# Will this change to a Trainium2 kernel pass its check?

The kernel runs 3 model parts in a row (lintf, moonenc, read2) on the 8 cores of one Trainium2 chip. It is written with Tile and Bass and kept as a source tree under src/, which a build step joins into one file. The check builds it, runs it in the instruction-level simulator with the race detector on, and compares the outputs with a reference. The source before the change passes.

## The change

~~~diff
--- a/src/lintf/norm1.py
+++ b/src/lintf/norm1.py
@@ -8,7 +8,7 @@
     for n in ("g_a", "b_a", "b_q", "b_k"):
         pool.wait_ge(K.ring[N["l." + n] % RING], 16 * (N["l." + n] // RING + 1))
     pool.tensor_copy(c.cols[:, : C.EARLY], c.raw[:, : C.EARLY]).then_inc(M.po1, 1)
-    pool.wait_ge(M.po1, 3)
+    pool.wait_ge(M.po1, 4)
     b = c.cols[:, C.B_QK : C.B_QK + 2]
     pool.tensor_scalar(c.cols[:, C.NEG_B : C.NEG_B + 2], b, -1.0, None, OP.mult).then_inc(M.po1, 1)
     pool.tensor_scalar(c.cols[:, C.B_ONE : C.B_ONE + 2], b, 1.0, None, OP.add).then_inc(M.po1, 1)
@@ -27,11 +27,11 @@
         dve.tensor_scalar(var, var, C.EPS, None, OP.add).then_inc(M.dv1, 1)
         pool.wait_ge(M.dv1, 4 * i + 3)
         norm.inverse(pool, rstd, var, K.c.half[:]).then_inc(M.po1, 1)
-        if i == 1:
+        if i == 2:
             vectors(K)
         if i < 5:
             stats(K, i + 1)
-        dve.wait_ge(M.po1, i + 1 if i < 2 else i + 4)
+        dve.wait_ge(M.po1, i + 1 if i < 3 else i + 4)
         if i < 3:
             norm.minus(dve, L.nmr[:, i : i + 1], mean, rstd).then_inc(M.dv1, 1)
             act.wait_ge(M.dv1, 4 * i + 5)
@@ -59,7 +59,7 @@
     return K.l.hT[:, j, g * C.HALF : (g + 1) * C.HALF], src, c[:, C.G_A + j : C.G_A + j + 1], c[:, C.B_A + j : C.B_A + j + 1]
 def out_act(K, g, blocks):
     act, M = K.act, K.lm
-    act.wait_ge(M.po1, 3)
+    act.wait_ge(M.po1, 4)
     act.wait_ge(M.pe1, 3 if g == 0 else 9)
     for j in blocks:
         dst, src, gain, bias = block(K, g, j)
--- a/src/lintf/program.py
+++ b/src/lintf/program.py
@@ -58,12 +58,12 @@
     for i in (2, 3):
         mlp.down(K, i)
     mlp.send(K, 1)
-    mlp.bias(K)
-    mlp.total(K, 0)
     for i in (4, 5):
         mlp.down(K, i)
         mlp.send(K, i - 2)
     K.act.preload_act_table(AF.Exp)
+    mlp.bias(K)
+    mlp.total(K, 0)
     fill.window(K, WINDOWS[0])
     for p in (1, 2, 3):
         mlp.total(K, p)
--- a/src/lintf/project.py
+++ b/src/lintf/project.py
@@ -36,7 +36,7 @@
             last.then_inc(M.pe1, 1)
 def elu_act(K, g):
     act, L, M, c = K.act, K.l, K.lm, K.c.cols
-    act.wait_ge(M.po1, 5)
+    act.wait_ge(M.po1, 6)
     for n in range(2):
         act.wait_ge(M.pe1, 4 + n if g == 0 else 10 + n)
         if g == 1:
--- a/src/read2/mlp.py
+++ b/src/read2/mlp.py
@@ -76,13 +76,15 @@
     pool.wait_ge(T.dv, 10)
     pool.wait_ge(T.ac, 3)
     exchange.scatter(pool, R.ptA[:], R.part[:], T.land_pt, T.sent, "R (S r) c -> S (R r) c", r=C.OWN)
+def residual(K):
+    R, z = K.r, K.pairs[0][: C.OWN, :, : C.HALF]
+    pe, one, cut = K.pe, K.c.ident[: C.OWN, : C.OWN], C.WIDE - C.HALF
+    mm.chain(pe, z[:, 0, :], [(one, R.y[:, : C.HALF])], stop=False)
+    mm.chain(pe, z[:, 1, :cut], [(one, R.y[:, C.HALF :])], stop=False)
+    mm.chain(pe, z[:, 1, cut:], [(one, R.y[:, : C.EXTRA])], start=False, stop=False)
 def total(K):
     pe, dve, pool, R, T = K.pe, K.dve, K.pool, K.r, K.rm
     z = K.pairs[0][: C.OWN, :, : C.HALF]
-    one, cut = K.c.ident[: C.OWN, : C.OWN], C.WIDE - C.HALF
-    mm.chain(pe, z[:, 0, :], [(one, R.y[:, : C.HALF])], stop=False)
-    mm.chain(pe, z[:, 1, :cut], [(one, R.y[:, C.HALF :])], stop=False)
-    mm.chain(pe, z[:, 1, cut:], [(one, R.y[:, : C.EXTRA])], start=False, stop=False)
     pe.wait_ge(T.land_pt, 16)
     for n in range(2):
         mm.chain(pe, z[:, n, :], [(K.c.pick[:, 80 : 80 + C.OWN], R.ptA[:, n * C.HALF : (n + 1) * C.HALF])], start=False).then_inc(T.pe, 1)
--- a/src/read2/program.py
+++ b/src/read2/program.py
@@ -1,14 +1,21 @@
+from src.common import banks, warm
 from src.read2 import combine, fill, mlp, readout
 from src.read2.config import WINDOWS
 def enter(K):
+    def spin(bank, count):
+        warm.spin(K.pe, K.c.ident, banks.bank(K.pairs, bank), count)
     K.dve.wait_ge(K.mm.dvC, 18)
     mlp.enter(K)
     fill.window(K, WINDOWS[7])
+    spin(5, 8)
     mlp.hidden(K)
     mlp.partial(K)
     fill.window(K, WINDOWS[8])
+    mlp.residual(K)
+    spin(3, 2)
     mlp.total(K)
     fill.window(K, WINDOWS[9])
+    spin(3, 8)
 def leave(K):
     readout.run(K)
     combine.mixer(K)
~~~

## Review

The diff moves vectors(K) in src/lintf/norm1.py from i == 1 to i == 2 and raises three waits on M.po1 from 3 to 4 and 5 to 6. The question for this file: in what order do all increments of po1 come, and which waits on po1 and dv1 stand in it?

~~~text
$ cat -n src/lintf/norm1.py | sed -n '1,80p'
1	from src.common import banks, mm, norm
2	from src.common.names import AF, OP
3	from src.common.stream import RING
4	from src.lintf import config as C
5	from src.order import N
6	def vectors(K):
7	    pool, c, M = K.pool, K.c, K.lm
8	    for n in ("g_a", "b_a", "b_q", "b_k"):
9	        pool.wait_ge(K.ring[N["l." + n] % RING], 16 * (N["l." + n] // RING + 1))
10	    pool.tensor_copy(c.cols[:, : C.EARLY], c.raw[:, : C.EARLY]).then_inc(M.po1, 1)
11	    pool.wait_ge(M.po1, 3)
12	    b = c.cols[:, C.B_QK : C.B_QK + 2]
13	    pool.tensor_scalar(c.cols[:, C.NEG_B : C.NEG_B + 2], b, -1.0, None, OP.mult).then_inc(M.po1, 1)
14	    pool.tensor_scalar(c.cols[:, C.B_ONE : C.B_ONE + 2], b, 1.0, None, OP.add).then_inc(M.po1, 1)
15	def stats(K, i):
16	    dve, L, M, n = K.dve, K.l, K.lm, N[f"l.x{i}"]
17	    dve.wait_ge(K.ring[n % RING], 16 * (n // RING + 1))
18	    norm.moments(dve, L.st[:, i % 2], L.x[:, i, :], C.D).then_inc(M.dv1, 1)
19	def rows(K):
20	    dve, pool, act, L, M = K.dve, K.pool, K.act, K.l, K.lm
21	    stats(K, 0)
22	    for i in range(C.TILES):
23	        mv, mean, var, rstd = L.mv[:, i], L.mv[:, i, 0:1], L.mv[:, i, 1:2], L.rstd[:, i : i + 1]
24	        dve.wait_ge(M.dv1, max(4 * i, 1))
25	        dve.bn_aggr(mv, L.st[:, i % 2]).then_inc(M.dv1, 1)
26	        dve.wait_ge(M.dv1, 4 * i + 2)
27	        dve.tensor_scalar(var, var, C.EPS, None, OP.add).then_inc(M.dv1, 1)
28	        pool.wait_ge(M.dv1, 4 * i + 3)
29	        norm.inverse(pool, rstd, var, K.c.half[:]).then_inc(M.po1, 1)
30	        if i == 1:
31	            vectors(K)
32	        if i < 5:
33	            stats(K, i + 1)
34	        dve.wait_ge(M.po1, i + 1 if i < 2 else i + 4)
35	        if i < 3:
36	            norm.minus(dve, L.nmr[:, i : i + 1], mean, rstd).then_inc(M.dv1, 1)
37	            act.wait_ge(M.dv1, 4 * i + 5)
38	            norm.center_act(act, L.xh[:, i, :], L.x[:, i, :], L.nmr[:, i : i + 1], rstd).then_inc(M.ac1, 1)
39	        else:
40	            dve.wait_ge(M.pe1, i - 2)
41	            norm.center(dve, L.xh[:, i % 3, :], L.x[:, i, :], mean, rstd).then_inc(M.dv1, 1)
42	def turns(K, tiles):
43	    pe, L, M = K.pe, K.l, K.lm
44	    for i in tiles:
45	        if i < 3:
46	            pe.wait_ge(M.ac1, i + 1)
47	        else:
48	            pe.wait_ge(M.dv1, min(4 * i + 5, 24))
49	        x = L.xh[:, i % 3, :].rearrange("p (c j) -> p j c", j=8)
50	        for b in range(4):
51	            if i == 3:
52	                pe.wait_ge(M.ac1, 2 * b + 5)
53	            out = banks.half(K.pairs, b)[:, :768].rearrange("p (j i c) -> p j i c", j=2, i=3)
54	            last = mm.turn(pe, K.c.ident, [(out[:, j, i % 3, :], x[:, 2 * b + j, :]) for j in range(2)])
55	        last.then_inc(M.pe1, 1)
56	def block(K, g, j):
57	    c = K.c.cols
58	    src = banks.half(K.pairs, j // 2)[:, (j % 2) * C.HALF : (j % 2 + 1) * C.HALF]
59	    return K.l.hT[:, j, g * C.HALF : (g + 1) * C.HALF], src, c[:, C.G_A + j : C.G_A + j + 1], c[:, C.B_A + j : C.B_A + j + 1]
60	def out_act(K, g, blocks):
61	    act, M = K.act, K.lm
62	    act.wait_ge(M.po1, 3)
63	    act.wait_ge(M.pe1, 3 if g == 0 else 9)
64	    for j in blocks:
65	        dst, src, gain, bias = block(K, g, j)
66	        act.activation(dst, src, AF.Identity, scale=gain, bias=bias).then_inc(M.ac1, 1)
67	def out_dve(K, g, blocks):
68	    dve, M = K.dve, K.lm
69	    dve.wait_ge(M.pe1, 9)
70	    for j in blocks:
71	        dst, src, gain, bias = block(K, g, j)
72	        dve.tensor_scalar(dst, src, gain, bias, OP.mult, OP.add).then_inc(M.dv1, 1)
~~~

Lines 10-34 give new po1 order: inverses of tiles 0 to 2 make 1 to 3, the copy 4, NEG_B and B_ONE 5 and 6, inverse of tile 3 makes 7, which line 34 awaits as i + 4. Hazards so far: another po1 reader with an old count, and the PE banks of warm.spin and residual. Which other lines in src/ use po1?

~~~text
$ grep -rnE '\bpo1\b|\.raw\b|NEG_B|B_ONE|warm\.spin|def spin' src
src/common/warm.py:2:def spin(pe, ident, bank, count):
src/common/consts.py:12:        self.raw = z.put("raw", [P, 64], BF)
src/moonenc/mlp.py:20:    warm.spin(pe, K.c.ident, banks.bank(K.pairs, 6), 1)
src/moonenc/mlp.py:34:    warm.spin(pe, K.c.ident, banks.bank(K.pairs, 6), 2)
src/moonenc/project.py:10:    pool.tensor_copy(c.cols[: C.KP, C.GAIN : C.GAIN + 16], c.raw[: C.KP, C.GAIN : C.GAIN + 16]).then_inc(M.vec, 1)
src/moonenc/loads.py:5:        return c.raw[: C.KP, at : at + 4], ins[name][l].rearrange("(p b) -> p b", b=4)
src/moonenc/attend.py:80:    def spin(count):
src/moonenc/attend.py:81:        warm.spin(K.pe, K.c.ident, banks.bank(K.pairs, 7), count)
src/moonenc/program.py:10:    def spin(bank, count):
src/moonenc/program.py:11:        warm.spin(K.pe, K.c.ident, banks.bank(K.pairs, bank), count)
src/read2/readout.py:33:    out = R.nm if g == 0 else R.raw
src/read2/readout.py:37:        dve.tensor_tensor(R.nm[:, g : g + 1], R.raw[:, g : g + 1], R.nm[:, g - 1 : g], OP.min).then_inc(T.mx, 1)
src/read2/plan.py:40:        self.raw = z.put("raw", [P, 8], F32)
src/lintf/norm1.py:10:    pool.tensor_copy(c.cols[:, : C.EARLY], c.raw[:, : C.EARLY]).then_inc(M.po1, 1)
src/lintf/norm1.py:11:    pool.wait_ge(M.po1, 3)
src/lintf/norm1.py:13:    pool.tensor_scalar(c.cols[:, C.NEG_B : C.NEG_B + 2], b, -1.0, None, OP.mult).then_inc(M.po1, 1)
src/lintf/norm1.py:14:    pool.tensor_scalar(c.cols[:, C.B_ONE : C.B_ONE + 2], b, 1.0, None, OP.add).then_inc(M.po1, 1)
src/lintf/norm1.py:29:        norm.inverse(pool, rstd, var, K.c.half[:]).then_inc(M.po1, 1)
src/lintf/norm1.py:34:        dve.wait_ge(M.po1, i + 1 if i < 2 else i + 4)
src/lintf/norm1.py:62:    act.wait_ge(M.po1, 3)
src/lintf/config.py:11:NEG_B, B_ONE = 54, 56
src/lintf/project.py:39:    act.wait_ge(M.po1, 5)
src/lintf/project.py:45:        act.activation(L.e[:, n, :], src, AF.Relu, scale=-1.0, bias=c[:, C.NEG_B + n : C.NEG_B + n + 1]).then_inc(M.ac1, 1)
src/lintf/project.py:55:        dve.scalar_tensor_tensor(out[:, at], src, c.cols[:, C.B_ONE + n : C.B_ONE + n + 1], L.e[:, n, :], OP.add, OP.max).then_inc(M.dv1, 1)
src/lintf/merge.py:10:    pool.tensor_copy(c.cols[:, C.G_M : C.B_UP + 4], c.raw[:, C.G_M : C.B_UP + 4]).then_inc(M.po3, 1)
src/lintf/plan.py:43:NAMES = ("pe1", "ac1", "dv1", "po1", "pe2", "ac2", "dv2", "pe3", "ac3", "dv3", "po3", "up", "hid", "dn", "pd", "pa", "sm", "bp", "bd", "ba", "bs", "y", "ready", "sent")
src/lintf/loads.py:5:    return c.raw[:, at : at + n], ins[name].rearrange("(p j) -> p j", p=P)
src/lintf/program.py:17:    def spin(bank, count):
src/lintf/program.py:18:        warm.spin(K.pe, K.c.ident, banks.bank(K.pairs, bank), count)
~~~

Lines 6-41 of src/lintf/norm1.py showed the po1 order; the diff also moves the residual matmuls of src/read2/mlp.py into a new function ahead of spin(3, 2). The question for this file: which waits stand before the identity matmuls on bank pair 0, and what wrote and read the banks that total uses?

~~~text
$ cat -n src/read2/mlp.py | sed -n '1,80p'
1	from src.common import banks, exchange, mm, norm
2	from src.common.names import AF, OP
3	from src.common.stream import RING
4	from src.read2 import config as C
5	from src.order import N
6	def wait_load(K, engine, name):
7	    n = N["r." + name]
8	    engine.wait_ge(K.ring[n % RING], 16 * (n // RING + 1))
9	def inverse_rms(K, first, second, dv0, po0, meanwhile=None):
10	    dve, pool, R, T = K.dve, K.pool, K.r, K.rm
11	    mean, var = R.mv[:, 0:1], R.mv[:, 1:2]
12	    norm.moments(dve, R.st[:, 0:1], first, first.shape[-1])
13	    norm.moments(dve, R.st[:, 1:2], second, second.shape[-1]).then_inc(T.dv, 1)
14	    dve.wait_ge(T.dv, dv0 + 1)
15	    dve.bn_aggr(R.mv[:], R.st[:]).then_inc(T.dv, 1)
16	    dve.wait_ge(T.dv, dv0 + 2)
17	    dve.scalar_tensor_tensor(R.ms[:], mean, mean, var, OP.mult, OP.add).then_inc(T.dv, 1)
18	    dve.wait_ge(T.dv, dv0 + 3)
19	    dve.tensor_scalar(R.ms[:], R.ms[:], C.EPS, None, OP.add).then_inc(T.dv, 1)
20	    pool.wait_ge(T.dv, dv0 + 4)
21	    norm.inverse(pool, R.rstd[:], R.ms[:], K.c.half[: C.OWN]).then_inc(T.po, 1)
22	    if meanwhile:
23	        meanwhile()
24	    dve.wait_ge(T.po, po0 + 1)
25	def enter(K):
26	    dve, pool, R, T = K.dve, K.pool, K.r, K.rm
27	    inverse_rms(K, R.y, R.y[:, : C.EXTRA], 0, 0)
28	    wait_load(K, dve, "g_m")
29	    dve.scalar_tensor_tensor(R.h1[:, : C.WIDE], R.y, R.rstd[:], R.gain[:, 0, : C.WIDE], OP.mult, OP.mult)
30	    dve.scalar_tensor_tensor(R.h1[:, C.WIDE :], R.y[:, : C.EXTRA], R.rstd[:], R.gain[:, 0, C.WIDE :], OP.mult, OP.mult).then_inc(T.dv, 1)
31	    pool.wait_ge(T.dv, 5)
32	    exchange.gather(pool, R.h1A[:], R.h1[:], T.land_h1, T.sent, "R r c -> S (R r) c")
33	def hidden(K):
34	    pe, act, dve, R, T = K.pe, K.act, K.dve, K.r, K.rm
35	    x = R.h1A[:].rearrange("p (c b) -> p b c", b=C.KB)
36	    pe.wait_ge(T.land_h1, 16)
37	    turned = [banks.half(K.pairs, n)[: C.KP, :384] for n in range(2)]
38	    for n in range(2):
39	        mm.turn(pe, K.c.ident, [(turned[n][:, b * 128 : (b + 1) * 128], x[:, 3 * n + b, :]) for b in range(3)]).then_inc(T.pe, 1)
40	    dve.wait_ge(T.pe, 1)
41	    dve.tensor_copy(R.hT[:, 0:3, :].rearrange("p b t -> p (b t)"), turned[0]).then_inc(T.dv, 1)
42	    act.wait_ge(T.pe, 2)
43	    act.activation(R.hT[:, 3:6, :].rearrange("p b t -> p (b t)"), turned[1], AF.Copy).then_inc(T.ac, 1)
44	    for n in ("gate", "up"):
45	        wait_load(K, pe, n)
46	    pe.wait_ge(T.dv, 6)
47	    pe.wait_ge(T.ac, 1)
48	    acc = banks.bank(K.pairs, 2)
49	    mm.chain(pe, acc[:, : 2 * C.HID], [(R.hT[:, b, :], R.gu[:, b, :]) for b in range(C.KB)]).then_inc(T.pe, 1)
50	    act.wait_ge(T.pe, 3)
51	    act.activation(R.th[:], acc[:, : C.HID], AF.Tanh, scale=0.5).then_inc(T.ac, 1)
52	    dve.wait_ge(T.ac, 2)
53	    dve.scalar_tensor_tensor(R.th[:], R.th[:], 1.0, acc[:, : C.HID], OP.add, OP.mult).then_inc(T.dv, 1)
54	    dve.wait_ge(T.dv, 7)
55	    dve.scalar_tensor_tensor(R.hid[:], R.th[:], 0.5, acc[:, C.HID : 2 * C.HID], OP.mult, OP.mult).then_inc(T.dv, 1)
56	def partial(K):
57	    pe, act, dve, pool, R, T = K.pe, K.act, K.dve, K.pool, K.r, K.rm
58	    out = banks.half(K.pairs, 3)[: C.KP, :256]
59	    hid = R.hid[:].rearrange("p (c m) -> p m c", m=2)
60	    pe.wait_ge(T.dv, 8)
61	    mm.turn(pe, K.c.ident, [(out[:, m * 128 : (m + 1) * 128], hid[:, m, :]) for m in range(2)]).then_inc(T.pe, 1)
62	    dve.wait_ge(T.pe, 4)
63	    dve.tensor_copy(R.hidT[:].rearrange("p m t -> p (m t)"), out).then_inc(T.dv, 1)
64	    wait_load(K, pe, "wd")
65	    pe.wait_ge(T.dv, 9)
66	    for n in range(2):
67	        at = slice(n * C.HALF, (n + 1) * C.HALF)
68	        acc = banks.bank(K.pairs, 4 + n)[:, : C.HALF]
69	        mm.chain(pe, acc, [(R.hidT[:, m, :], R.wd[:, m, at]) for m in range(2)]).then_inc(T.pe, 1)
70	        if n == 0:
71	            dve.wait_ge(T.pe, 5)
72	            dve.tensor_copy(R.part[:, at], acc).then_inc(T.dv, 1)
73	        else:
74	            act.wait_ge(T.pe, 6)
75	            act.activation(R.part[:, at], acc, AF.Copy).then_inc(T.ac, 1)
76	    pool.wait_ge(T.dv, 10)
77	    pool.wait_ge(T.ac, 3)
78	    exchange.scatter(pool, R.ptA[:], R.part[:], T.land_pt, T.sent, "R (S r) c -> S (R r) c", r=C.OWN)
79	def total(K):
80	    pe, dve, pool, R, T = K.pe, K.dve, K.pool, K.r, K.rm
~~~

The grep put raw also in src/moonenc/loads.py and src/lintf/merge.py, yet po1 readers only in src/lintf/norm1.py and project.py:39. Line 39 and diff's 6 agree. Lines 65 and 62-63 order bank 3 before its spin; bank 5 is open. In which lines do banks get assigned in src/, and where are the fill windows defined?

~~~text
$ grep -rnE 'banks\.(bank|half|pair)\(|pairs\[|WINDOWS =|fill\.window|def (window|bank|half)\b' src
src/common/banks.py:4:def bank(pairs, k):
src/common/banks.py:5:    return pairs[k // 2][:, k % 2, :]
src/common/banks.py:6:def half(pairs, k):
src/common/banks.py:7:    return pairs[k // 2][:, k % 2, :].bitcast(BF)
src/moonenc/mlp.py:15:    out = banks.half(K.pairs, 0)
src/moonenc/mlp.py:20:    warm.spin(pe, K.c.ident, banks.bank(K.pairs, 6), 1)
src/moonenc/mlp.py:22:    acc = banks.bank(K.pairs, 1)[: C.OWN, : C.D]
src/moonenc/mlp.py:34:    warm.spin(pe, K.c.ident, banks.bank(K.pairs, 6), 2)
src/moonenc/mlp.py:39:        acc = banks.bank(K.pairs, 4 + g)
src/moonenc/mlp.py:54:    acc = banks.bank(K.pairs, 0)[: C.OWN, : C.D]
src/moonenc/project.py:20:        mm.chain(pe, banks.bank(K.pairs, 2 + n)[: C.OWN, : C.D], [(M.hT[:, b, :], M.w[name][:, b, : C.D]) for b in range(C.KB)]).then_inc(T.peA, 1)
src/moonenc/project.py:24:    qk = K.pairs[1][: C.OWN, :, : C.D].rearrange("p t (h e) -> p t h e", e=C.E)
src/moonenc/project.py:28:    v = banks.bank(K.pairs, 4)[: C.OWN, : C.D].rearrange("p (h e) -> p h e", e=C.E)
src/moonenc/normed.py:22:        bank = banks.half(K.pairs, 2 * pair + n)
src/moonenc/normed.py:26:        bank = banks.half(K.pairs, 2 * pair + n)
src/moonenc/attend.py:8:    k0, k1, q = (banks.half(K.pairs, n)[:52] for n in (4, 5, 6))
src/moonenc/attend.py:29:        out = K.pairs[i % 2][:, n, :384]
src/moonenc/attend.py:34:    softmax.minus_max(K.dve, K.m.nm[:, i : i + 1], K.pairs[i % 2][:, :, :384]).then_inc(K.mm.mx, 1)
src/moonenc/attend.py:41:    softmax.exps(act, pr, K.pairs[i % 2][:, :, :384], M.nm[:, i : i + 1], M.rs[:, i : i + 1]).then_inc(T.ex, 1)
src/moonenc/attend.py:49:    out = banks.half(K.pairs, 4 + i % 2)
src/moonenc/attend.py:53:    T, src, dst = K.mm, banks.half(K.pairs, 4 + i % 2)[:, :768], K.m.pT[:, i % 2].rearrange("p t q -> p (t q)")
src/moonenc/attend.py:67:    out = banks.bank(K.pairs, 6)[:, i * 52 : (i + 1) * 52]
src/moonenc/attend.py:75:    out = banks.bank(K.pairs, 6)[:, :312].rearrange("p (i e) -> p i e", e=52)
src/moonenc/attend.py:81:        warm.spin(K.pe, K.c.ident, banks.bank(K.pairs, 7), count)
src/moonenc/program.py:11:        warm.spin(K.pe, K.c.ident, banks.bank(K.pairs, bank), count)
src/moonenc/program.py:23:            fill.window(K, WINDOWS[3])
src/moonenc/program.py:35:            fill.window(K, WINDOWS[4])
src/moonenc/program.py:41:        fill.window(K, WINDOWS[1 if l == 0 else 5])
src/moonenc/program.py:44:        mlp.merge(K, l, lambda: (fill.window(K, second), spin(6, 4)))
src/read2/config.py:6:_WINDOWS = (
src/read2/config.py:15:WINDOWS = [range(end - len(w), end) for w, end in zip(_WINDOWS, _ENDS)]
src/read2/readout.py:7:    a, b = (banks.half(K.pairs, n) for n in (2, 3))
src/read2/readout.py:23:    out = [K.pairs[g % 2][:, n, :] for n in range(2)]
src/read2/readout.py:34:    softmax.minus_max(dve, out[:, g : g + 1], K.pairs[g % 2][:]).then_inc(T.mx, 1)
src/read2/readout.py:44:    softmax.exps(act, pr, K.pairs[g % 2][:], R.nm[:, g : g + 1], R.gs[:, g : g + 1]).then_inc(T.ex, 1)
src/read2/readout.py:52:    out = banks.half(K.pairs, 4 + g % 2)
src/read2/readout.py:63:    out = K.pairs[3][:, :, : C.HALF]
src/read2/mlp.py:37:    turned = [banks.half(K.pairs, n)[: C.KP, :384] for n in range(2)]
src/read2/mlp.py:48:    acc = banks.bank(K.pairs, 2)
src/read2/mlp.py:58:    out = banks.half(K.pairs, 3)[: C.KP, :256]
(82 lines in all)
~~~

Lines 81 onward of total were not reached, and bank 5 of src/read2/program.py's spins still lacks its earlier reader. The diff also moves mlp.bias and mlp.total in src/lintf/program.py. Where are these functions defined, and which of their lines use the semaphores pd, bp, bd, ba, bs and dn listed at plan.py:43?

~~~text
$ grep -rnE 'def |M\.(pd|pa|sm|bp|bd|ba|bs|y|dn|hid|up|ready|sent)\b' src/lintf/mlp.py
7:def up(K, p):
16:            pe.wait_ge(M.hid, 2 * (g - 3) + 2)
22:        last.then_inc(M.up, 1)
23:        act.wait_ge(M.up, g + 1)
27:            act.activation(L.hid[:, m, i * P : (i + n) * P], src, AF.Gelu_apprx_tanh, bias=c[:, C.B_UP + m : C.B_UP + m + 1]).then_inc(M.hid, 1)
28:def down(K, i):
32:    pe.wait_ge(M.hid, 4 * (i // 2) + 4)
36:        pe.wait_ge(M.pd if i % 2 else M.pa, (i - 3) // 2 + 1)
38:    mm.chain(pe, acc, [(L.hid[:, m, i * P : (i + 1) * P], L.wd[:, m, : C.NEXT]) for m in range(4)]).then_inc(M.dn, 1)
40:        dve.wait_ge(M.dn, i + 1)
41:        dve.tensor_copy(L.part[:, i, : C.NEXT], acc).then_inc(M.pd, 1)
43:        act.wait_ge(M.dn, i + 1)
44:        act.activation(L.part[:, i, : C.NEXT], acc, AF.Copy).then_inc(M.pa, 1)
45:def send(K, p):
48:    pool.wait_ge(M.pd, (i + n + 1) // 2)
49:    pool.wait_ge(M.pa, (i + n) // 2)
51:    exchange.scatter(pool, dst, src, getattr(M, f"land_p{p}"), M.sent, "R (S r) i c -> S (R r) i c", r=16)
52:def bias(K):
59:def total(K, p):
67:        m.then_inc(M.sm, 1)
68:def result(K):
71:    dve.wait_ge(M.sm, 1)
72:    dve.tensor_tensor(L.y[:, : C.NEXT], banks.bank(K.pairs, 2)[:96, : C.NEXT], L.x2[:, : C.NEXT], OP.add).then_inc(M.y, 1)
~~~

The greps placed down, bias, total and result in src/lintf/mlp.py:28-72, and the list of banks was cut at 40 of 82 lines. The diff moves bias and total(K, 0) behind down(4), down(5) and their sends. Which bank does each of these write, and does total accumulate in a bank that down overwrites or reads?

~~~text
$ cat -n src/lintf/mlp.py | sed -n '1,75p'
1	from src.common import banks, exchange, mm
2	from src.common.names import AF, OP, P
3	from src.common.stream import RING
4	from src.lintf import config as C
5	from src.order import N
6	DOWN = (7, 0, 1)
7	def up(K, p):
8	    pe, act, L, M, c = K.pe, K.act, K.l, K.lm, K.c.cols
9	    i, n = C.PIECES[p]
10	    if p == 0:
11	        pe.wait_ge(K.ring[N["l.wu"] % RING], 16 * (N["l.wu"] // RING + 1))
12	    pe.wait_ge(getattr(M, f"land_h{p}"), 16)
13	    rows = L.h2A[:, p].rearrange("p s i j r -> p j i s r")
14	    for g in (2 * p, 2 * p + 1):
15	        if g >= 3:
16	            pe.wait_ge(M.hid, 2 * (g - 3) + 2)
17	        acc = banks.bank(K.pairs, 4 + g % 3)
18	        for k in range(2):
19	            m = 2 * (g % 2) + k
20	            out = acc[:, k * n * P : (k + 1) * n * P].rearrange("p (i s r) -> p i s r", i=n, r=16)
21	            last = mm.chain(pe, out, [(L.wu[:, j, :].rearrange("p (c m) -> p m c", m=4)[:, m, :], rows[:, j]) for j in range(8)])
22	        last.then_inc(M.up, 1)
23	        act.wait_ge(M.up, g + 1)
24	        for k in range(2):
25	            m = 2 * (g % 2) + k
26	            src = acc[:, k * n * P : (k + 1) * n * P]
27	            act.activation(L.hid[:, m, i * P : (i + n) * P], src, AF.Gelu_apprx_tanh, bias=c[:, C.B_UP + m : C.B_UP + m + 1]).then_inc(M.hid, 1)
28	def down(K, i):
29	    pe, act, dve, L, M = K.pe, K.act, K.dve, K.l, K.lm
30	    if i == 0:
31	        pe.wait_ge(K.ring[N["l.wd"] % RING], 16 * (N["l.wd"] // RING + 1))
32	    pe.wait_ge(M.hid, 4 * (i // 2) + 4)
33	    if i in (1, 2):
34	        pe.wait_ge(M.ac3, 4 + i)
35	    if i >= 3:
36	        pe.wait_ge(M.pd if i % 2 else M.pa, (i - 3) // 2 + 1)
37	    acc = banks.bank(K.pairs, DOWN[i % 3])[:, : C.NEXT]
38	    mm.chain(pe, acc, [(L.hid[:, m, i * P : (i + 1) * P], L.wd[:, m, : C.NEXT]) for m in range(4)]).then_inc(M.dn, 1)
39	    if i % 2 == 0:
40	        dve.wait_ge(M.dn, i + 1)
41	        dve.tensor_copy(L.part[:, i, : C.NEXT], acc).then_inc(M.pd, 1)
42	    else:
43	        act.wait_ge(M.dn, i + 1)
44	        act.activation(L.part[:, i, : C.NEXT], acc, AF.Copy).then_inc(M.pa, 1)
45	def send(K, p):
46	    pool, L, M = K.pool, K.l, K.lm
47	    i, n = C.SENDS[p]
48	    pool.wait_ge(M.pd, (i + n + 1) // 2)
49	    pool.wait_ge(M.pa, (i + n) // 2)
50	    dst, src = L.got[:, i : i + n, : C.NEXT], L.part[:, i : i + n, : C.NEXT]
51	    exchange.scatter(pool, dst, src, getattr(M, f"land_p{p}"), M.sent, "R (S r) i c -> S (R r) i c", r=16)
52	def bias(K):
53	    pe, M, c = K.pe, K.lm, K.c
54	    pe.wait_ge(K.ring[N["l.b_mdown"] % RING], 16 * (N["l.b_mdown"] // RING + 1))
55	    pe.wait_ge(M.dv3, 10)
56	    pe.wait_ge(M.ac3, 4)
57	    row = slice(C.ROW_D, C.ROW_D + 1)
58	    mm.chain(pe, banks.bank(K.pairs, 2)[:96, : C.NEXT], [(c.ones[row, :96], c.rows[row, : C.NEXT])], stop=False)
59	def total(K, p):
60	    pe, L, M = K.pe, K.l, K.lm
61	    i0, n = C.SENDS[p]
62	    pe.wait_ge(getattr(M, f"land_p{p}"), 16)
63	    last = p == len(C.SENDS) - 1
64	    pairs = [(K.c.pick[:, 80 - 16 * i : 176 - 16 * i], L.got[:, i, : C.NEXT]) for i in range(i0, i0 + n)]
65	    m = mm.chain(pe, banks.bank(K.pairs, 2)[:96, : C.NEXT], pairs, start=False, stop=last)
66	    if last:
67	        m.then_inc(M.sm, 1)
68	def result(K):
69	    dve, L, M = K.dve, K.l, K.lm
70	    dve.wait_ge(M.ac3, 6)
71	    dve.wait_ge(M.sm, 1)
72	    dve.tensor_tensor(L.y[:, : C.NEXT], banks.bank(K.pairs, 2)[:96, : C.NEXT], L.x2[:, : C.NEXT], OP.add).then_inc(M.y, 1)
~~~

The greps gave src/moonenc/mlp.py lines 20 to 54 with banks 6, 1, 4 + g and 0, which precede src/read2/program.py's new spin on bank 5. Line 44 of moonenc/program.py calls mlp.merge. The question: who last reads bank 5 in moonenc, and does PE wait for that reader before the later matmuls?

~~~text
$ cat -n src/moonenc/mlp.py | sed -n '12,70p'
12	    pe0, dv0 = l * C.PE_C, l * C.DV_C
13	    pe.wait_ge(T.land_mix[l], 16)
14	    x = M.mixA[l][:].rearrange("p s e -> p (s e)").rearrange("p (c b) -> p b c", b=4)
15	    out = banks.half(K.pairs, 0)
16	    mm.turn(pe, K.c.ident, [(out[: C.KP, b * C.OWN : (b + 1) * C.OWN], x[:, b, :]) for b in range(4)]).then_inc(T.peC, 1)
17	    dve.wait_ge(T.peC, pe0 + 1)
18	    dve.tensor_copy(M.mT[:].rearrange("p b t -> p (b t)"), out[: C.KP, : 4 * C.OWN]).then_inc(T.dvC, 1)
19	    wait_load(K, f"wo{l}")
20	    warm.spin(pe, K.c.ident, banks.bank(K.pairs, 6), 1)
21	    pe.wait_ge(T.dvC, dv0 + 1)
22	    acc = banks.bank(K.pairs, 1)[: C.OWN, : C.D]
23	    mm.chain(pe, acc, [(M.mT[:, b, :], M.w["o"][:, b, : C.D]) for b in range(C.KB)]).then_inc(T.peC, 1)
24	    dve.wait_ge(T.peC, pe0 + 2)
25	    dve.tensor_tensor(M.x[:], acc, M.x0 if l == 0 else M.x[:], OP.add).then_inc(T.dvC, 1)
26	    dve.wait_ge(T.dvC, dv0 + 2)
27	    meanwhile()
28	    normed.rows(K, M.x[:], T.dvC, T.poC, l * C.PO_C, dv0 + 2)
29	    normed.turned(K, M.hM, C.GAIN + 8 * l + 4, 1, T.peC, T.acC, T.dvC, pe0 + 2, l * C.AC_C, dv0 + 2)
30	def hidden(K, l):
31	    pe, act, M, T = K.pe, K.act, K.m, K.mm
32	    wait_load(K, f"up{l}")
33	    wait_load(K, f"b_up{l}")
34	    warm.spin(pe, K.c.ident, banks.bank(K.pairs, 6), 2)
35	    pe.wait_ge(T.dvC, l * C.DV_C + 8)
36	    pe.wait_ge(T.acC, l * C.AC_C + 2)
37	    m = 0
38	    for g, count in enumerate(C.UP):
39	        acc = banks.bank(K.pairs, 4 + g)
40	        for n in range(count):
41	            pairs = []
42	            for b in range(C.KB):
43	                k = C.KP + (b == C.KB - 1)
44	                pairs.append((M.up[:k, b, : C.HID].rearrange("p (c m) -> p m c", m=C.HB)[:, m + n, :], M.hM[:k, b, :]))
45	            last = mm.chain(pe, acc[:, n * C.OWN : (n + 1) * C.OWN], pairs)
46	        last.then_inc(T.peC, 1)
47	        act.wait_ge(T.peC, l * C.PE_C + 5 + g)
48	        dst = M.hid[:, m : m + count, :].rearrange("p m t -> p (m t)")
49	        act.activation(dst, acc[:, : count * C.OWN], AF.Gelu_apprx_tanh).then_inc(T.acC, 1)
50	        m += count
51	    act.preload_act_table(AF.Exp)
52	def second(K, l):
53	    pe, dve, M, T = K.pe, K.dve, K.m, K.mm
54	    acc = banks.bank(K.pairs, 0)[: C.OWN, : C.D]
55	    row = slice(C.ROW, C.ROW + 1)
56	    wait_load(K, "b_dn")
57	    mm.chain(pe, acc, [(K.c.ones[row, : C.OWN], K.c.rows[row, l * C.D : (l + 1) * C.D])], stop=False)
58	    wait_load(K, f"dn{l}")
59	    m = 0
60	    for g, count in enumerate(C.UP):
61	        pe.wait_ge(T.acC, l * C.AC_C + 3 + g)
62	        last = mm.chain(pe, acc, [(M.hid[:, m + n, :], M.dn[:, m + n, : C.D]) for n in range(count)], start=False, stop=g == 2)
63	        m += count
64	    last.then_inc(T.peC, 1)
65	    dve.wait_ge(T.peC, l * C.PE_C + 8)
66	    dve.tensor_tensor(M.x[:] if l == 0 else M.y[:], acc, M.x[:], OP.add).then_inc(T.dvC, 1)
~~~

Lines 6-65 answer the banks: down uses 7, 0, 1 and bias and total use 2, so none collide; moonenc lines 49 and 61 put the ACT read of bank 5 before PE's chain of g = 1 in second. Open: sends 2 and 3 no longer wait for land_p0 of total(K, 0), seen at line 62. In src/lintf/plan.py, what memory do got and part share with other tiles?

~~~text
$ cat -n src/lintf/plan.py | sed -n '1,60p'
1	from src.common.arena import Zone
2	from src.common.names import BF, F32, P
3	class Plan:
4	    def __init__(self, nc):
5	        def zone(name):
6	            return Zone(nc, name, "l")
7	        self.x = zone("x").put("x", [P, 6, 1024], BF)
8	        self.xh = zone("hid").put("xh", [P, 3, 1024], BF)
9	        self.hT = zone("norm").put("hT", [P, 8, 768], BF)
10	        z = zone("qkv")
11	        self.wq, self.wk, self.wv = (z.put(n, [P, 8, P], BF) for n in ("wq", "wk", "wv"))
12	        self.wo = zone("wo").put("wo", [P, 8, 1024], BF)
13	        z = zone("mlp")
14	        self.wd = z.put("wd", [P, 4, 1024], BF)
15	        self.wu = z.put("wu", [P, 8, 512], BF)
16	        self.h2A = zone("x").put("h2A", [P, 3, 8, 2, 8, 16], BF)
17	        self.got = zone("norm").put("got", [P, 6, 1024], BF)
18	        self.hid = zone("hid").put("hid", [P, 4, 768], BF)
19	        self.part = zone("wo").put("part", [P, 6, 1024], BF)
20	        z = zone("keep")
21	        self.qT = z.put("qT", [P, 768], BF)
22	        self.kT = z.put("kT", [P, 768], BF)
23	        self.e = z.put("e", [P, 2, 384], F32)
24	        self.xh2 = z.put("xh2", [96, 1024], BF, at=3072)
25	        z.at = 6144
26	        self.ktok = z.put("ktok", [P, 5, P], BF)
27	        self.va = z.put("va", [P, 6, 2, 65], BF)
28	        self.A = z.put("A", [P, 2, 6, P], BF)
29	        self.state = z.put("state", [P, 5, 130], BF)
30	        self.mix = z.put("mix", [P, 6, P], BF)
31	        self.mixT = z.put("mixT", [P, 8, 6, 16], BF)
32	        self.mixA = z.put("mixA", [P, 8, 96], BF)
33	        self.xo = z.put("xo", [96, 1024], BF)
34	        self.h2 = z.put("h2", [P, 6, 8, 16], BF)
35	        z.at = 21696
36	        self.x2 = z.put("x2", [96, 1024], F32)
37	        self.y = z.put("y", [96, 1024], BF)
38	        self.st = z.put("st", [P, 2, 2, 6], F32)
39	        self.mv = z.put("mv", [P, 6, 2], F32)
40	        self.rstd = z.put("rstd", [P, 6], F32)
41	        self.nmr = z.put("nmr", [P, 3], F32)
42	        self.den = z.put("den", [P, 6, 2], F32)
43	NAMES = ("pe1", "ac1", "dv1", "po1", "pe2", "ac2", "dv2", "pe3", "ac3", "dv3", "po3", "up", "hid", "dn", "pd", "pa", "sm", "bp", "bd", "ba", "bs", "y", "ready", "sent")
44	LANDS = ("mix", "h0", "h1", "h2", "p0", "p1", "p2", "p3", "b0", "b1")
45	class Marks:
46	    def __init__(self, tc):
47	        for n in NAMES:
48	            setattr(self, n, tc.alloc_semaphore("l_" + n, fresh=n == "ready"))
49	        for n in LANDS:
50	            setattr(self, "land_" + n, tc.alloc_semaphore("l_land_" + n, fresh=True))
~~~

Lines 9, 16-19 show got over hT in zone norm and part over wo; lines 12 and 32 of src/lintf/mlp.py hold down(4) for land_h2, so the removed land_p0 wait still seems covered. Open: the banks that fill.window uses next to spin(5, 8), spin(3, 2) and spin(3, 8). What does the body of src/read2/fill.py address?

~~~text
$ grep -rnE '^def |_(bank|BANK)|pairs|banks\.|pe\.(matmul|wait_ge)|mm\.chain|(dve|act|pool)\.wait_ge|for .* in' src/read2/fill.py
6:def wait_all(K, engine, units):
8:def turns(K, units):
10:    for u in units:
12:        gaps.wait_bank(pe, K.rm.fd, K.rm.fa, C.FILL, u)
14:        pe.wait_ge(K.ring[load % RING], 16 * (load // RING + 1))
15:        out = banks.half(K.pairs, C.FILL[u][0])
17:            pairs = [(out[:, t * P : (t + 1) * P], R.tab[:, g * C.TILES + t, b * P : (b + 1) * P]) for t in range(C.TILES)]
19:            pairs = [(out[64 * (t // 4) : 64 * (t // 4) + 64, (t % 4) * P : (t % 4 + 1) * P], R.tab[:, g * C.TILES + t, 512:]) for t in range(C.TILES)]
20:        mm.turn(pe, K.c.ident, pairs).then_inc(K.rm.fp, 1)
21:def out(K, units, engine):
23:    for u in units:
27:        src = banks.half(K.pairs, C.FILL[u][0])
30:            K.dve.wait_ge(K.rm.fp, u + 1)
33:            K.act.wait_ge(K.rm.fp, u + 1)
35:def window(K, units):
~~~

Lines 15 and 27 of src/read2/fill.py take the bank from C.FILL[u][0], written by PE at 20 and copied out under fp at 30 and 33; they did not give the banks, nor did that grep show warm.py. In src/read2/config.py, which banks does FILL give the units of WINDOWS[7], [8] and [9], next to bank 5 and bank 3?

~~~text
$ cat -n src/read2/config.py | sed -n '1,40p'
1	D, WIDE, EXTRA, HID, OWN, EPS = 576, 416, 160, 192, 16, 1e-6
2	KB, KP = 6, 96
3	GROUPS, TILES = 6, 8
4	HALF = 288
5	SLOT = (1, 2, 3, 0, 4, 5)
6	_WINDOWS = (
7	    ((5, "act"), (6, "dve"), (5, "act"), (6, "dve")),
8	    ((4, "act"), (5, "dve")), ((5, "act"), (7, "act")),
9	    ((5, "act"), (7, "act")), ((5, "act"), (7, "dve"), (6, "dve"), (5, "act"), (7, "dve"), (6, "dve")),
10	    ((7, "dve"), (4, "act"), (5, "dve")), ((5, "act"), (7, "act")),
11	    ((7, "dve"), (6, "act"), (7, "dve")), ((6, "act"), (7, "dve"), (6, "act"), (7, "dve")), ((6, "act"), (7, "dve")),
12	)
13	FILL = sum(_WINDOWS, ())
14	_ENDS = [sum(map(len, _WINDOWS[: n + 1])) for n in range(len(_WINDOWS))]
15	WINDOWS = [range(end - len(w), end) for w, end in zip(_WINDOWS, _ENDS)]
~~~

Lines 7-12 of src/read2/config.py answer it: window 7 uses 7 and 6, windows 8 and 9 use 6 and 7, so banks 3 and 5 are spared; window 6 put 5 before moonenc's hidden. Open: bias and vectors now read c.rows and c.raw later. Which lines place ROW_D, EARLY and the loads over them?

~~~text
$ grep -rnE '\bROW(_[A-Z])?\b.*=|c\.rows\[|c\.raw\[|"(rows|raw)"|EARLY|G_A\b.*=|^GAIN|\bGAIN\b.*= [0-9]|guard|lm\.(dn|sm|pd|pa|ac3|dv3|po3|hid|up|y|pe1|ac1|dv1)\b|"(dn|sm|pd|pa|ac3|dv3|po3|pe1|ac1|dv1)", ?[0-9]' src
src/schedule.py:32:    stream.run(K.act, K, order.EARLY, order.N, loads)
src/common/consts.py:12:        self.raw = z.put("raw", [P, 64], BF)
src/common/consts.py:15:        self.rows = z.put("rows", [P, 1024], BF)
src/order.py:1:EARLY = ("l.g_a", "l.b_a", "l.b_q", "l.b_k")
src/order.py:11:N = {name: n for n, name in enumerate(EARLY + FIRST + tuple(x for x in REST if isinstance(x, str)))}
src/moonenc/config.py:7:GAIN = 38
src/moonenc/config.py:8:ROW = 64
src/moonenc/mlp.py:57:    mm.chain(pe, acc, [(K.c.ones[row, : C.OWN], K.c.rows[row, l * C.D : (l + 1) * C.D])], stop=False)
src/moonenc/project.py:10:    pool.tensor_copy(c.cols[: C.KP, C.GAIN : C.GAIN + 16], c.raw[: C.KP, C.GAIN : C.GAIN + 16]).then_inc(M.vec, 1)
src/moonenc/loads.py:5:        return c.raw[: C.KP, at : at + 4], ins[name][l].rearrange("(p b) -> p b", b=4)
src/moonenc/loads.py:13:        "m.b_dn": (c.rows[C.ROW : C.ROW + 1, : 2 * C.D], ins["b_down"][:, :].rearrange("l c -> (l c)")[None, :]),
src/moonenc/program.py:18:        K.dve.wait_ge(K.lm.y if l == 0 else T.dvC, 1 if l == 0 else C.DV_C)
src/moonenc/program.py:39:            K.pe.wait_ge(K.lm.y, 3)
src/read2/plan.py:5:    READOUT = ("stA", "pkA", "finA", "h2T", "pr", "pT", "o", "pack", "raw", "nm", "al", "gs", "stat", "cf", "cs", "small", "wide", "mixer", "fin")
src/read2/plan.py:40:        self.raw = z.put("raw", [P, 8], F32)
src/lintf/norm1.py:10:    pool.tensor_copy(c.cols[:, : C.EARLY], c.raw[:, : C.EARLY]).then_inc(M.po1, 1)
src/lintf/config.py:9:G_A, B_A, B_QK, G_M, B_M, B_UP = 0, 8, 16, 18, 26, 34
src/lintf/config.py:10:EARLY = 18
src/lintf/config.py:12:ROW_O, ROW_D = 0, 32
src/lintf/mlp.py:58:    mm.chain(pe, banks.bank(K.pairs, 2)[:96, : C.NEXT], [(c.ones[row, :96], c.rows[row, : C.NEXT])], stop=False)
src/lintf/project.py:9:        K.pe.wait_ge(K.lm.ac1, 4 + j)
src/lintf/project.py:11:        K.pe.wait_ge(K.lm.ac1, 16 + j)
src/lintf/project.py:13:        K.pe.wait_ge(K.lm.dv1, 21 + j)
src/lintf/merge.py:10:    pool.tensor_copy(c.cols[:, C.G_M : C.B_UP + 4], c.raw[:, C.G_M : C.B_UP + 4]).then_inc(M.po3, 1)
src/lintf/merge.py:18:        pairs = [(c.ident[:96, :96], L.xo[:, at]), (c.ones[0:1, :96], c.rows[C.ROW_O : C.ROW_O + 1, at])]
src/lintf/late.py:33:        pairs = [(c.ones[row, :96], c.rows[row, at])] + [(c.pick[:, 80 - 16 * i : 176 - 16 * i], L.got[:, i, at]) for i in range(6)]
src/lintf/loads.py:5:    return c.raw[:, at : at + n], ins[name].rearrange("(p j) -> p j", p=P)
src/lintf/loads.py:26:        "l.b_o": (c.rows[C.ROW_O : C.ROW_O + 1, :], ins["b_o"][None, :]),
src/lintf/loads.py:34:        "l.b_mdown": (c.rows[C.ROW_D : C.ROW_D + 1, :], ins["b_mdown"][None, :]),
~~~

The grep gives rows 32 to ROW_D against ROW 64 in moonenc, and raw columns 0 to 17 against 18 to 37 and GAIN 38 up, so the later reads in bias and vectors meet no load. Open: spin(3, 8) after total. In src/read2/mlp.py from line 79, does total end with a reader of bank 3, or of banks 0 and 1 after residual?

~~~text
$ cat -n src/read2/mlp.py | sed -n '79,115p'
79	def total(K):
80	    pe, dve, pool, R, T = K.pe, K.dve, K.pool, K.r, K.rm
81	    z = K.pairs[0][: C.OWN, :, : C.HALF]
82	    one, cut = K.c.ident[: C.OWN, : C.OWN], C.WIDE - C.HALF
83	    mm.chain(pe, z[:, 0, :], [(one, R.y[:, : C.HALF])], stop=False)
84	    mm.chain(pe, z[:, 1, :cut], [(one, R.y[:, C.HALF :])], stop=False)
85	    mm.chain(pe, z[:, 1, cut:], [(one, R.y[:, : C.EXTRA])], start=False, stop=False)
86	    pe.wait_ge(T.land_pt, 16)
87	    for n in range(2):
88	        mm.chain(pe, z[:, n, :], [(K.c.pick[:, 80 : 80 + C.OWN], R.ptA[:, n * C.HALF : (n + 1) * C.HALF])], start=False).then_inc(T.pe, 1)
89	    dve.wait_ge(T.pe, 8)
90	    inverse_rms(K, z[:, 0, :], z[:, 1, :], 10, 1)
91	    wait_load(K, dve, "g_out")
92	    gain = R.gain[:, 1, :].rearrange("p (n c) -> p n c", n=2)
93	    dve.scalar_tensor_tensor(R.h2[:].rearrange("p (n c) -> p n c", n=2), z, R.rstd[:], gain, OP.mult, OP.mult).then_inc(T.dv, 1)
94	    pool.wait_ge(T.dv, 15)
95	    exchange.gather(pool, R.h2A[:], R.h2[:], T.land_h2, T.sent, "R r c -> S (R r) c")
~~~

Lines 86-95 answer it: after residual the readers of banks 0 and 1 wait for T.pe 8, and total touches no bank 3. The body of warm.spin and the program files were not opened and weigh as slightly open. The question left is whether the check finds any of these orders broken.

## Verdict

1. norm1.py: vectors moves behind the inverse of tile 2. New po1 order: inverses 1-3, copy 4, NEG_B and B_ONE 5 and 6, tile 3's inverse 7. Waits of 4 (lines 11 and 62), 6 (project.py:39), i + 1 for i < 3 and i + 4 after match. The grep showed no other po1 wait; all increments are Pool's. ACT's larger waits hang on DVE's third variance and on the loads awaited at line 9; no cycle appears in the lines read.
2. vectors and bias read c.raw and c.rows later. Columns 0-17 and row 32 are apart from columns 18 and up, GAIN 38 and row 64.
3. lintf bias and total use bank 2, down uses 7, 0 and 1. Sends 2 and 3 lose the land_p0 order, but down(4) needs hid 12, thus land_h2 (mlp.py:12, 32). That likely implies that peers finished hT, over which got lies.
4. residual keeps its place after PE's waits T.dv 6, T.ac 1 and T.dv 9, so banks 0 and 1 were read out.
5. spin(5, 8): moonenc's Gelu read of bank 5 is awaited at moonenc/mlp.py:61; window 7 uses 7 and 6. spin(3, 2): hidT's copy is awaited at read2/mlp.py:65. spin(3, 8): total has no bank 3 reader, windows 8 and 9 use 6 and 7.
6. Weightiest risk: a spin over a live bank. It is closed except for warm.spin's unread body, likely confined to its bank, and program order in moonenc. Likely outcome: passes.

Forecast: passes.

## The check

~~~text
tile_stack_lintf_moonenc_read2.py: 40 modules, 1615 lines
Relative error of output 0 in the simulator: 3.094e-03
Relative error of output 1 in the simulator: 3.569e-03
Relative error of output 2 in the simulator: 8.937e-03
1 passed
~~~

## What the pass rests on

The check printed 1 passed, with relative errors of 3.094e-03, 3.569e-03 and 8.937e-03. The likely support is the raised count at src/lintf/norm1.py:62, as the copy of c.raw into c.cols is now po1 increment 4. In src/lintf/program.py, where does out_act for group 0 stand, and does ACT meet another wait before it?

~~~text
$ cat -n src/lintf/program.py | sed -n '1,60p'
1	from src.common import banks, exchange, warm
2	from src.common.names import AF
3	from src.lintf import merge, mix, mlp, norm1, project
4	from src.moonenc.project import tables
5	from src.read2 import fill
6	from src.read2.config import WINDOWS
7	def start(K):
8	    K.act.preload_act_table(AF.Exp)
9	    K.c.make(K.pool, K.made)
10	    K.pool.memset(K.l.va[:], 1.0).then_inc(K.made, 1)
11	    K.pool.memset(K.l.state[:], 0.0).then_inc(K.made, 1)
12	    exchange.credit(K.pool, K.lm.ready, K.lm.sent)
13	    K.c.picker(K.nc, K.made)
14	    for e in (K.pe, K.act, K.dve):
15	        e.wait_ge(K.made, 9)
16	def run(K):
17	    def spin(bank, count):
18	        warm.spin(K.pe, K.c.ident, banks.bank(K.pairs, bank), count)
19	    start(K)
20	    spin(4, 12)
21	    norm1.rows(K)
22	    for i in range(3):
23	        norm1.turns(K, [i])
24	        spin(7, 3)
25	    norm1.out_act(K, 0, range(8))
26	    project.sums(K, 0)
27	    project.elu_act(K, 0)
28	    norm1.turns(K, range(3, 6))
29	    norm1.out_act(K, 1, range(4))
30	    norm1.out_dve(K, 1, range(4, 8))
31	    project.elu_dve(K, 0)
32	    project.sums(K, 1)
33	    project.elu_act(K, 1)
34	    project.elu_dve(K, 1)
35	    merge.vectors(K)
36	    tables(K)
37	    mix.scores(K, lambda count: spin(6, count))
38	    mix.masked(K)
39	    mix.states(K)
40	    mix.outputs(K, lambda count: spin(5, count))
41	    mix.divided(K)
42	    mix.turned(K, lambda count: spin(5, count))
43	    merge.residual(K)
44	    spin(5, 8)
45	    merge.sums(K)
46	    spin(5, 10)
47	    merge.normed(K)
48	    merge.turned(K)
49	    merge.spread(K)
50	    K.act.preload_act_table(AF.Gelu_apprx_tanh)
51	    spin(5, 14)
52	    mlp.up(K, 0)
53	    mlp.up(K, 1)
54	    for i in (0, 1):
55	        mlp.down(K, i)
56	    mlp.send(K, 0)
57	    mlp.up(K, 2)
58	    for i in (2, 3):
59	        mlp.down(K, i)
60	    mlp.send(K, 1)
~~~

Lines 21-25 of src/lintf/program.py answer it: out_act for group 0 follows the three turns on bank halves, and those lines show no other wait on ACT after rows. Line 62 is thus the likely guard of the copied gain and bias. The question is whether the race detector sees the copy and the read unordered once the count is back at 3.

With vectors behind tile 2's inverse, Pool's copy of c.raw into c.cols is po1 increment 4. The wait for 4 in out_act orders that copy before ACT reads gain and bias from c.cols. With 3, tile 2's inverse already meets the wait, and the chain through dv1, ac1 and pe1 carries no more than that inverse. Nothing then orders the copy before the first activations of group 0, so a data race on c.cols between Pool and ACT should be reported, likely in all 8 workers.

~~~diff
--- a/src/lintf/norm1.py
+++ b/src/lintf/norm1.py
@@ -59,7 +59,7 @@
     return K.l.hT[:, j, g * C.HALF : (g + 1) * C.HALF], src, c[:, C.G_A + j : C.G_A + j + 1], c[:, C.B_A + j : C.B_A + j + 1]
 def out_act(K, g, blocks):
     act, M = K.act, K.lm
-    act.wait_ge(M.po1, 4)
+    act.wait_ge(M.po1, 3)
     act.wait_ge(M.pe1, 3 if g == 0 else 9)
     for j in blocks:
         dst, src, gain, bias = block(K, g, j)
~~~

The build should succeed and the run should stop with a RaceCondition on c.cols, likely between Pool's tensor_copy in vectors at norm1.py:10 and the ACT activation in out_act at norm1.py:66; no deadlock is expected.

~~~text
tile_stack_lintf_moonenc_read2.py: 40 modules, 1615 lines
E   concourse.bass_interp.WorkerRaceCondition: Worker process crashed during simulation: 1 (exit code 1), 2 (exit code 1), 3 (exit code 1), 4 (exit code 1), 5 (exit code 1), 6 (exit code 1), 7 (exit code 1), 8 (exit code 1)
E   Worker 1 raised bass_rust.RaceCondition: Single-core race (core 0)
E   READ(timed_kernel/c_cols_100) without proper synchronization with prior op WRITE(timed_kernel/c_cols_100) which is Pool instruction #18, but this READ is only synchronized with Pool instructions through #17.
E   Prior Instruction I-387 :  PL TensorCopy wait:S[load3]>=16 out=[dt.float32@timed_kernel/c_cols_100_set:[[64, 128], [1, 18]]] in=[dt.bfloat16@timed_kernel/c_raw_99_set:[[64, 128], [1, 18]]]  update:S[l_po1]++1 layer=timed_kernel
E   Current Instruction I-469 : ACT Activation wait:S[l_pe1]>=3 out=[dt.bfloat16@timed_kernel/l_hT_107_set:[[6144, 128], [1, 384]]] in=[dt.bfloat16@pair0_set:[[2048, 128], [1, 384]], dt.float32@timed_kernel/c_cols_100_set+8:[[64, 128], [1, 1]], dt.float32@timed_kernel/c_cols_100_set:[[64, 128], [1, 1]], 0] func=ActivationFunctionType.Identity  update:S[l_ac1]++1 layer=timed_kernel
E   Prior WRITE AP: PhysicalAccessPattern(ap=[[64, 128], [1, 18]], offset=0, dtype=dt.float32, dynamic_ap_info=None, memref='timed_kernel/c_cols_100', memsetref='timed_kernel/c_cols_100_set', shape_register=None, bass_ap=None)
E   Current READ AP: PhysicalAccessPattern(ap=[[64, 128], [1, 1]], offset=8, dtype=dt.float32, dynamic_ap_info=None, memref='timed_kernel/c_cols_100', memsetref='timed_kernel/c_cols_100_set', shape_register=None, bass_ap=None)
E   Shadow view of prior WRITE:62
E   Shadow view of current READ:131
E   Prior Instruction Traceback:
E     File "test_sim_stack_lintf_moonenc_read2.py", line 1161, in test_tile_stack_lintf_moonenc_read2
E       _rtest()
E     File "test_sim_stack_lintf_moonenc_read2.py", line 867, in test_tile_stack_lintf_moonenc_read2
E       _ret = tile_stack_lintf_moonenc_read2_kernel(tc, ins, outs)
E     File "src/main.py:12, in tile_stack_lintf_moonenc_read2_kernel
E       schedule__run(tc, ins, outs)
E     File "src/schedule.py:62, in schedule__run
E       lintf_program__run(K)
E     File "src/lintf/program.py:21, in lintf_program__run
E       lintf_norm1__rows(K)
E     File "src/lintf/norm1.py:31, in lintf_norm1__rows
E       lintf_norm1__vectors(K)
E     File "src/lintf/norm1.py:10, in lintf_norm1__vectors
E       pool.tensor_copy(c.cols[:, : lintf_config__EARLY], c.raw[:, : lintf_config__EARLY]).then_inc(M.po1, 1)
E   Current Instruction Traceback:
E     File "test_sim_stack_lintf_moonenc_read2.py", line 1161, in test_tile_stack_lintf_moonenc_read2
E       _rtest()
E     File "test_sim_stack_lintf_moonenc_read2.py", line 867, in test_tile_stack_lintf_moonenc_read2
E       _ret = tile_stack_lintf_moonenc_read2_kernel(tc, ins, outs)
E     File "src/main.py:12, in tile_stack_lintf_moonenc_read2_kernel
E       schedule__run(tc, ins, outs)
E     File "src/schedule.py:62, in schedule__run
E       lintf_program__run(K)
E     File "src/lintf/program.py:25, in lintf_program__run
E       lintf_norm1__out_act(K, 0, range(8))
E     File "src/lintf/norm1.py:66, in lintf_norm1__out_act
E       act.activation(dst, src, common_names__AF.Identity, scale=gain, bias=bias).then_inc(M.ac1, 1)
E   caused by RuntimeError: in instruction I-469: OpDebugInfo(OpDebugInfoData { op_name: None, tensorizer_id: None, filename: Some("tile_stack_lintf_moonenc_read2.py"), lineno: Some(719), bass_funcname: Some("lintf_norm1__out_act"), kernel_name: Some("test_tile_stack_lintf_moonenc_read2:timed_kernel"), 
E   (The other workers' errors are in this exception's `raised`, and on stderr.)
1 failed
~~~

## Why

In src/lintf/norm1.py the change moves vectors behind tile 2's inverse, so Pool's copy of c.raw into c.cols becomes increment 4 of po1 instead of 3, and the wait in out_act rises from 3 to 4 with it. The changed kernel passed. With that wait alone put back to 3, the run failed with RaceCondition: ACT's activation at line 66 read c.cols synchronized with Pool instructions only through #17, while the copy at line 10 was #18. The runs do not isolate the other changed waits on po1, the moved bias and total of lintf, or residual and the spins of read2. In these runs, out_act's wait on po1 held where its count equalled the place of the copy into c.cols among po1's increments, and one lower raced.

Read before the verdict: src/lintf/norm1.py:1-80, src/read2/mlp.py:1-80, src/lintf/mlp.py:1-75, src/moonenc/mlp.py:12-70, src/lintf/plan.py:1-60, src/read2/config.py:1-40, src/read2/mlp.py:79-115.
